# Will this change to a Trainium2 kernel pass its check?

The kernel runs 3 model parts in a row (bertl, olmo1, exaone) on the 8 cores of one Trainium2 chip. It is written with Tile and Bass and kept as a source tree under src/, which a build step joins into one file. The check builds it, runs it in the instruction-level simulator with the race detector on, and compares the outputs with a reference. The source before the change passes.

## The change

~~~diff
--- a/src/bertl/plan.py
+++ b/src/bertl/plan.py
@@ -14,7 +14,7 @@
     rows += [("b_wo", 147 * KB, (P, 1024), BF, "start", "b_out")]
     for i, n in enumerate(SPREAD):
         rows += [(f"b_{n}A", (183 + i) * KB, (P, 512), BF, "b_attend", "b_close"), (f"b_{n}B", 15 * KB + 512 * i, (P, 256), BF, "b_attend", "o_out")]
-    rows += [("b_vecA", 3 * KB, (2, 6, 512), BF, "start", "b_close"), ("b_vecB", 9 * KB, (4, 6, 256), BF, "start", "o_out")]
+    rows += [("b_vecA", 3 * KB, (2, 6, 512), BF, "start", "b_close"), ("b_vecB", 12 * KB, (4, 6, 256), BF, "start", "o_out")]
     rows += [("b_xo", 189 * KB, (96, 1024), BF, "start", "b_out")]
     rows += [(f"b_b{n}", 192 * KB + 32 * i, (P, 4 if n == "up" else 1), F32, "start", "b_down") for i, n in enumerate(("q", "k", "up"))]
     rows += [("b_bv", 192 * KB + 256, (P, P), BF, "start", "b_attend")]
@@ -33,6 +33,6 @@
         width = 512 if n == "A" else 256
         rows += [(f"b_x1t{n}", at, (P, width), BF, "b_out", "b_up"), (f"b_xg{n}", to * KB, (P, 8, width), BF, "b_out", "b_down")]
     for i, n in enumerate((*pieces("A"), *pieces("B"))):
-        rows += [(f"b_{x}{n}", (at + 2 * i) * KB, (P, 1024), BF, "b_attend", "o_out" if n in pieces("B") else "b_close") for x, at in (("s", 69), ("g", 81))]
+        rows += [(f"b_{x}{n}", (at + 2 * i) * KB, (P, 1024), BF, "b_attend", last) for x, at, last in (("s", 69, "o_enter"), ("g", 81, "o_out" if n in pieces("B") else "b_close"))]
     return rows
 
--- a/src/common/softmax.py
+++ b/src/common/softmax.py
@@ -40,9 +40,10 @@
         nc.vector.wait_ge(self.exped.sem, 2 * u + 2)
         with nc.allow_low_precision(reason="operand of a matmul with the identity"):
             self.recip.up(nc.vector.reciprocal(self.inv[:, u, :], self.sm[:, u % 2, 2:4]))
-    def turn(self, u):
+    def turn(self, u, wait=True):
         nc, m = self.k.nc, self.width(u)
-        nc.tensor.wait_ge(self.exped.sem, 2 * u + 2)
+        if wait:
+            nc.tensor.wait_ge(self.exped.sem, 2 * u + 2)
         if u >= 2:
             nc.tensor.wait_ge(*self.copied_at(u - 2))
         bank = self.tbank[u % len(self.tbank)][:].bitcast(BF)
--- a/src/exaone/keys.py
+++ b/src/exaone/keys.py
@@ -1,6 +1,6 @@
 from src.common.base import BF, P
 from src.common.order import end
-def run(k, lo, hi):
+def run(k, lo, hi, by_act=False):
     nc, t = k.nc, k.t
     flipped, by_ve, by_ac, freed = k.pe[0], k.ve[0], k.ac[0], {}
     banks = [k.bank[i] for i in (3, 0, 1, 2)]
@@ -14,7 +14,7 @@
                 ins = nc.tensor.transpose(bank[:, i * P : (i + 1) * P], src, t["ident"][:])
             made = flipped.up(ins)
             out = t[f"e_kT{u // 2}"][:, 2 * (u % 2) : 2 * (u % 2) + 2, :].rearrange("p b s -> p (b s)")
-            engine, copy, by = (nc.scalar, nc.scalar.copy, by_ac) if u % 2 else (nc.vector, nc.vector.tensor_copy, by_ve)
+            engine, copy, by = (nc.scalar, nc.scalar.copy, by_ac) if by_act or u % 2 else (nc.vector, nc.vector.tensor_copy, by_ve)
             engine.wait_ge(flipped.sem, made)
             freed[u] = by.sem, by.up(copy(out, bank))
             end(ends, by, t[f"e_kT{u // 2}"], banks[u % 4])
--- a/src/olmo1/attend.py
+++ b/src/olmo1/attend.py
@@ -12,7 +12,8 @@
         ins = nc.tensor.matmul(to[:, lo:m], t["ident"][:], t["causal"][:], start=False, stop=True)
     soft.scored.up(ins)
 def mix(k, soft, u, i, po, count):
-    k.nc.tensor.wait_ge(*soft.copied_at(u))
+    if soft:
+        k.nc.tensor.wait_ge(*soft.copied_at(u))
     for h in range(2):
         for j in range(i + 1):
             ins = k.nc.tensor.matmul(po[:, h, i % 2 * P : i % 2 * P + P], k.t["o_v"][:, j, h * P : (h + 1) * P], k.t["o_pT"][:, i % 2, h, j * P : (j + 1) * P], start=j == 0, stop=j == i, skip_group_check=True)
@@ -43,7 +44,6 @@
         nc.tensor.wait_ge(turned.sem, 6)
         score(k, soft, 0, 0)
         score(k, soft, 1, 1)
-        made.up(qkv.project(k, 1, 1, bank[5]))
         soft.turn(0)
         mix(k, soft, 0, 0, po, mixed)
         nc.tensor.wait_ge(*soft.copied_at(0))
@@ -55,9 +55,6 @@
                 ins = soft.spread(ro[:, h, u * P : (u + 1) * P], u, h)
         mixed.up(ins)
         mix(k, soft, 1, 1, po, mixed)
-        for v in range(2):
-            ins = qkv.values(k, 1, v, bank[7])
-        made.up(ins)
         for h in range(2):
             nc.vector.wait_ge(raw.sem, 3 + 2 * h)
             if h:
@@ -82,7 +79,7 @@
         soft.expo(1)
         nc.scalar.wait_ge(mixed.sem, 2)
         kept.up(nc.scalar.copy(t["o_r"][:], ro))
-        end(ends, made, t["o_ng"], *(t[f"o_raw{n}"] for n in "qkv"), t["swap"], bank[3], bank[5], bank[7])
+        end(ends, made, t["o_ng"], *(t[f"o_raw{n}"] for n in "qkv"), t["swap"], bank[3])
         end(ends, mixed, t["o_qk0"], t["o_qk1"], t["o_v"], t["o_p"], t["o_pT"], t["o_inv"], t["ident"], t["causal"])
         end(ends, soft.exped, *bank[0:2], t["o_sm"])
         end(ends, soft.copied, bank[4])
@@ -90,6 +87,14 @@
         end(ends, kept, bank[2])
         end(ends, turned, t["o_rope"], t["o_cst"])
         end(ends, scaled, t["o_mixT0"], t["o_r"], bank[6])
+def rest(k):
+    t, made = k.t, k.pe[3]
+    with k.section("o_rest") as ends:
+        made.up(qkv.project(k, 1, 1, k.bank[5]))
+        for v in range(2):
+            ins = qkv.values(k, 1, v, k.bank[7])
+        made.up(ins)
+        end(ends, made, t["o_ng"], *(t[f"o_raw{n}"] for n in "qkv"), k.bank[5], k.bank[7])
 def second(k):
     nc, t, bank = k.nc, k.t, k.bank
     made, raw, turned = k.pe[3], k.ac[3], k.ve[4]
@@ -107,38 +112,49 @@
         end(ends, made, t["swap"])
         end(ends, raw, t["o_v"], bank[7])
         end(ends, turned, t["o_rope"], t["o_cst"], t["o_qk0"], t["o_qk1"], bank[3], bank[5])
-def unit(k, i):
-    nc, t, bank = k.nc, k.t, k.bank
-    a, b, to = ((0, 1, 4), (3, 5, 7))[i - 2]
-    scores = [bank[j][:, 0 : (i + 1) * P].unsqueeze(1) for j in (a, b)]
-    last = i == 3
-    soft = Softmax(k, lambda u: (i + 1) * P, lambda u: scores, [bank[to]], t["o_p"], t["o_sm"], t["o_inv"][:, i - 2 : i - 1, :])
-    mixed, kept, scaled = k.pe[2], k.ac[1], k.ve[3]
-    po, ro = (bank[j][:].rearrange("p (h c) -> p h c", h=2) for j in (6, 2))
-    with k.section(f"o_unit{i}") as ends:
-        score(k, soft, 0, i)
-        soft.best(0)
-        soft.expo(0)
-        soft.inverse(0)
-        soft.turn(0)
-        copy(k, soft, 0, i)
-        if last:
-            nc.tensor.wait_ge(soft.recip.sem, 1)
-            for h in range(2):
-                for u in range(2):
-                    ins = k.nc.tensor.matmul(ro[:, h, u * P : (u + 1) * P], t["o_inv"][:, u, h : h + 1].to_broadcast([P, P]), t["ident"][:], start=True, stop=True, skip_group_check=True)
-            mixed.up(ins)
-            nc.scalar.wait_ge(mixed.sem, 1)
-            kept.up(nc.scalar.copy(t["o_r"][:], ro))
-            end(ends, kept, bank[2])
-        mix(k, soft, 0, i, po, mixed)
-        end(ends, mixed, t["o_qk0"], t["o_qk1"], t["o_v"], t["o_p"], t["o_pT"], t["ident"], t["causal"], *([t["o_inv"]] if last else [bank[6]]))
-        end(ends, soft.exped, bank[a], bank[b], t["o_sm"])
-        end(ends, soft.copied, bank[to])
-        end(ends, soft.recip, t["o_sm"], t["o_inv"])
-        if last:
-            nc.vector.wait_ge(kept.sem, 1)
-            nc.vector.wait_ge(mixed.sem, 2)
-            scale(k, 1, po, scaled)
-            end(ends, scaled, t["o_mixT1"], t["o_r"], bank[6])
+class Late:
+    def __init__(self, k, i):
+        self.k, self.i = k, i
+        self.a, self.b, self.to = ((0, 1, 4), (3, 5, 7))[i - 2]
+        scores = [k.bank[j][:, 0 : (i + 1) * P].unsqueeze(1) for j in (self.a, self.b)]
+        self.soft = Softmax(k, lambda u: (i + 1) * P, lambda u: scores, [k.bank[self.to]], k.t["o_p"], k.t["o_sm"], k.t["o_inv"][:, i - 2 : i - 1, :])
+        self.po, self.ro = (k.bank[j][:].rearrange("p (h c) -> p h c", h=2) for j in (6, 2))
+    def score(self):
+        k, t, soft = self.k, self.k.t, self.soft
+        with k.section(f"o_score{self.i}") as ends:
+            score(k, soft, 0, self.i)
+            soft.best(0)
+            soft.expo(0)
+            soft.inverse(0)
+            end(ends, soft.scored, t["o_qk0"], t["o_qk1"], t["ident"], t["causal"])
+            end(ends, soft.exped, k.bank[self.a], k.bank[self.b], t["o_p"], t["o_sm"])
+            end(ends, soft.recip, t["o_sm"], t["o_inv"])
+    def turn(self):
+        k, t, soft = self.k, self.k.t, self.soft
+        with k.section(f"o_turn{self.i}") as ends:
+            soft.turn(0, wait=False)
+            copy(k, soft, 0, self.i)
+            end(ends, soft.flipped, t["o_p"], t["ident"])
+            end(ends, soft.copied, t["o_pT"], k.bank[self.to])
+    def mix(self):
+        k, t, nc = self.k, self.k.t, self.k.nc
+        mixed, kept, scaled = k.pe[2], k.ac[1], k.ve[3]
+        last = self.i == 3
+        with k.section(f"o_mix{self.i}") as ends:
+            if last:
+                for h in range(2):
+                    for u in range(2):
+                        ins = nc.tensor.matmul(self.ro[:, h, u * P : (u + 1) * P], t["o_inv"][:, u, h : h + 1].to_broadcast([P, P]), t["ident"][:], start=True, stop=True, skip_group_check=True)
+                mixed.up(ins)
+                nc.scalar.wait_ge(mixed.sem, 1)
+                kept.up(nc.scalar.copy(t["o_r"][:], self.ro))
+                end(ends, kept, k.bank[2])
+                end(ends, mixed, t["o_inv"], t["ident"])
+            mix(k, None, 0, self.i, self.po, mixed)
+            end(ends, mixed, t["o_v"], t["o_pT"], k.bank[6])
+            if last:
+                nc.vector.wait_ge(kept.sem, 1)
+                nc.vector.wait_ge(mixed.sem, 2)
+                scale(k, 1, self.po, scaled)
+                end(ends, scaled, t["o_mixT1"], t["o_r"], k.bank[6])
 
--- a/src/olmo1/ffn.py
+++ b/src/olmo1/ffn.py
@@ -21,18 +21,18 @@
             acted.up(nc.scalar.activation(t["o_sgA"][:, j, :], k.bank[j % 4][:, 0:256], ACT.Silu))
         end(ends, made, *(t[f"o_wg{i}"] for i in range(8)), t["o_hgA"])
         end(ends, acted, t["o_sgA"], *(k.bank[j % 4] for j in range(lo, min(hi, lo + 4))))
-def ups(k, name):
+def ups(k, lo, hi):
     nc, t = k.nc, k.t
     made, done = k.pe[0], k.ve[0]
-    with k.section(f"o_ups{name}") as ends:
-        for j in range(8):
-            if j >= 4:
-                nc.tensor.wait_ge(done.sem, j - 3)
-            made.up(project(k, name, "u", j, k.bank[j % 4]))
-            nc.vector.wait_ge(made.sem, j + 1)
+    with k.section(f"o_ups{lo}") as ends:
+        for j in range(lo, hi):
+            if j >= lo + 4:
+                nc.tensor.wait_ge(done.sem, j - lo - 3)
+            made.up(project(k, "A", "u", j, k.bank[j % 4]))
+            nc.vector.wait_ge(made.sem, j - lo + 1)
             done.up(nc.vector.tensor_tensor(by_piece(t["o_hid"][:, j, :], 2), by_core(k.bank[j % 4][:, 0:256], 2), by_core(t["o_sgA"][:, j, :], 2), ALU.mult))
-        end(ends, made, t[f"o_hg{name}"], *(t[f"o_wu{i}"] for i in range(8)))
-        end(ends, done, t["o_sgA"], t["o_hid"], *k.bank[0:4])
+        end(ends, made, t["o_hgA"], *(t[f"o_wu{i}"] for i in range(8)))
+        end(ends, done, t["o_sgA"], t["o_hid"], *(k.bank[j % 4] for j in range(lo, min(hi, lo + 4))))
 def gate_up(k, name, lo, hi):
     nc, t = k.nc, k.t
     made = {"g": k.pe[0], "u": k.pe[1]}
--- a/src/olmo1/plan.py
+++ b/src/olmo1/plan.py
@@ -1,14 +1,14 @@
 from src.common.arena import KB
 from src.common.base import BF, F32, P
 def table():
-    rows = [(f"o_raw{n}", (131 + 8 * i) * KB, (P, 16, 256), BF, "b_up" if i else "b_out", "o_qkv") for i, n in enumerate("qkv")]
+    rows = [(f"o_raw{n}", at * KB, (P, 16, 256), BF, first, "o_qkv") for n, at, first in (("q", 155, "start"), ("k", 139, "b_up"), ("v", 147, "b_up"))]
     rows += [("o_fold", 163 * KB, (P, 4, 256), F32, "b_out", "b_down")]
-    rows += [(f"o_cs{i}", (12 + i) * KB, (P, 4, P), BF, "start", "o_enter") for i in range(2)]
-    rows += [("vec_a", 14 * KB, (P, 4, 4), BF, "start", "b_flip"), ("cols", 205 * KB + 512, (P, 16), F32, "b_flip", "b_down")]
+    rows += [(f"o_cs{i}", (9 + i) * KB, (P, 4, P), BF, "start", "o_enter") for i in range(2)]
+    rows += [("vec_a", 11 * KB, (P, 4, 4), BF, "start", "b_flip"), ("cols", 205 * KB + 512, (P, 16), F32, "b_flip", "b_down")]
     rows += [("o_cst", 194 * KB, (P, 2, 512), BF, "o_enter", "o_qkv")]
     rows += [("o_n0", 96 * KB, (P, 512), BF, "b_close", "o_enter"), ("o_nt", 97 * KB, (P, 512), BF, "b_close", "o_enter")]
     rows += [("o_ng", 175 * KB, (P, 8, 512), BF, "o_enter", "o_qkv")]
-    rows += [("o_rope", 3 * KB, (P, 4, 2, 256), BF, "o_qkv", "o_attend")]
+    rows += [("o_rope", 77 * KB, (P, 4, 2, 256), BF, "o_qkv", "o_attend")]
     rows += [(f"o_qk{h}", (188 + 2 * h) * KB, (P, 2, 512), BF, "o_qkv", "o_attend") for h in range(2)]
     rows += [("o_v", 192 * KB, (P, 4, 256), BF, "o_qkv", "o_attend")]
     rows += [("o_p", 184 * KB, (P, 2, 2, 512), BF, "o_attend", "o_attend"), ("o_pT", 163 * KB, (P, 2, 2, 512), BF, "o_attend", "o_attend")]
@@ -16,12 +16,12 @@
     rows += [("o_r", 201 * KB, (P, 2, 256), BF, "o_attend", "o_attend")]
     rows += [("o_sm", 205 * KB + 704, (P, 2, 4), F32, "o_attend", "o_attend"), ("o_inv", 205 * KB + 736, (P, 2, 2), BF, "o_attend", "o_attend")]
     rows += [("o_st0", 205 * KB + 768, (P, 12), F32, "b_close", "o_enter")]
-    rows += [("o_wo", 155 * KB, (P, 2, 2048), BF, "b_out", "o_out")]
-    for n, x, at in (("A", "s", (135, 139)), ("A", "g", (81, 85)), ("B", "s", (131, 151)), ("B", "g", (69, 73))):
+    rows += [("o_wo", 131 * KB, (P, 2, 2048), BF, "b_out", "o_out")]
+    for n, x, at in (("A", "s", (123, 127)), ("A", "g", (81, 85)), ("B", "s", (147, 151)), ("B", "g", (69, 73))):
         rows += [(f"o_{x}{n}{h}", at[h] * KB, (P, 2048), BF, "o_attend", "o_out") for h in range(2)]
     rows += [(f"o_wg{i}", (35 + 4 * i) * KB, (P, 2, 1024), BF, "o_qkv", "o_upB") for i in range(8)]
     rows += [(f"o_wu{i}", (67 + 4 * i) * KB, (P, 2, 1024), BF, "o_ffnA", "o_upB") for i in range(8)]
-    rows += [(f"o_wd{j}", (99 + 4 * j) * KB, (P, 2048), BF, "b_out", "o_downB") for j in range(8)]
+    rows += [(f"o_wd{j}", (99 + 4 * j) * KB, (P, 2048), BF, "o_out" if j < 6 else "o_ffnA", "o_downB") for j in range(8)]
     rows += [("o_gm", 183 * KB, (P, 512), BF, "o_attend", "o_out"), ("o_vec", 200 * KB, (4, 512), BF, "o_qkv", "o_out"), ("o_hid", 131 * KB, (P, 8, 256), BF, "o_ffnA", "o_downB")]
     rows += [("o_u", 196 * KB, (P, 512), F32, "o_out", "e_keys")]
     rows += [("o_sgA", 163 * KB, (P, 8, 256), BF, "o_ffnA", "o_ffnA")]
--- a/src/schedule.py
+++ b/src/schedule.py
@@ -31,7 +31,7 @@
     e_qkv.tables(k)
     b_loads.hidden(k, gate=(k.pe[2], 3))
     b_loads.own(k)
-    e_loads.past(k, "k", 0, 2)
+    o_loads.projections(k, "q")
     bridge(k, 7, 14)
     b_flip.run(k)
     out, got = ({n: [t[f"b_{x}{p}"] for p in pieces(n)] for n in "AB"} for x in "sg")
@@ -44,8 +44,7 @@
         o_tables.columns(k)
         b_out.spread(k, ("g_a", "b_a"))
         b_out.residual(k)
-        o_loads.projections(k, "q", gate=(k.pe[0], 1))
-        bridge(k, 5, 4)
+        bridge(k, 5, 8)
         b_out.add(k, "A")
         b_out.norm(k, "A", A)
         b_out.add(k, "B")
@@ -58,7 +57,6 @@
     o_fold.run(k, "q")
     bridge(k, 3, 6)
     o_loads.projections(k, "kv", gate=(k.pe[1], 1))
-    o_loads.output(k)
     with meeting(k, [*got["A"], *got["B"], t["o_ng"]], sems=4) as m:
         b_ffn.up(k, "A")
         for i in (0, 2):
@@ -66,8 +64,7 @@
             scatter(m, i // 2, got["A"][i : i + 2], out["A"][i : i + 2])
         b_ffn.up(k, "B")
         o_fold.run(k, "k")
-        e_loads.past(k, "k", 2, 4, gate=(k.pe[3], 1))
-        o_loads.hidden(k, "g", (0, 1))
+        o_loads.output(k, gate=(k.pe[3], 1))
         b_close.run(k, "A")
         b_ffn.down(k, "B", 0, 1)
         o_enter.norm(k)
@@ -78,47 +75,60 @@
     o_fold.run(k, "v")
     o_tables.run(k)
     o_enter.residual(k)
-    bridge(k, 7, 16)
+    bridge(k, 7, 24)
 def olmo1(k):
     t = k.t
     o_loads.gain(k)
-    o_loads.hidden(k, "g", range(2, 8), gate=(k.pe[3], 1))
+    e_loads.past(k, "k", 0, 4, gate=(k.pe[3], 1))
+    o_loads.hidden(k, "g", range(6))
     out, got = ({n: [t[f"o_{x}{n}{h}"] for h in range(2)] for n in "AB"} for x in "sg")
+    late = {i: o_attend.Late(k, i) for i in (2, 3)}
     with meeting(k, [*got["A"], *got["B"], t["o_hgA"]], sems=3) as m:
         o_attend.first(k)
         o_out.project(k, "A")
         scatter(m, 0, got["A"], out["A"])
+        o_attend.rest(k)
+        e_keys.run(k, 0, 2)
         o_attend.second(k)
-        o_attend.unit(k, 2)
+        e_keys.run(k, 2, 4)
+        late[2].score()
         o_out.spread(k)
-        o_loads.down(k, 0, 2, gate=(k.pe[1], 1))
+        o_loads.hidden(k, "g", (6, 7), gate=(k.pe[1], 1))
+        o_loads.down(k, 0, 1)
         o_out.add(k, "A")
         o_out.norm(k, "A")
         o_out.flip(k, "A")
         gather(m, 2, t["o_hgA"][:], t["o_htA"][:])
-        o_attend.unit(k, 3)
+        late[2].turn()
+        b_close.run(k, "B")
+        e_keys.run(k, 4, 6)
+        late[2].mix()
+        e_keys.run(k, 6, 8)
+        late[3].score()
+        o_ffn.gates(k, 0, 1)
+        late[3].turn()
+        o_ffn.gates(k, 1, 2)
+        late[3].mix()
+        o_ffn.gates(k, 2, 3)
         o_out.project(k, "B")
         scatter(m, 1, got["B"], out["B"])
     y0 = {n: k.nc.dram_tensor(f"y0{n}", [8, 128, g.width], BF) for n, g in GROUPS}
-    b_close.run(k, "B")
-    e_keys.run(k, 0, 8)
+    o_ffn.gates(k, 3, 7)
     e_attend.clear(k)
-    o_ffn.gates(k, 0, 3)
     o_out.add(k, "B")
     o_loads.hidden(k, "u", range(8))
-    o_loads.down(k, 2, 8)
+    o_loads.down(k, 1, 8)
     e_loads.queries(k)
     e_loads.past(k, "v", 0, 4)
     with meeting(k, [t["o_hgB"], *y0.values()]) as m:
-        o_ffn.gates(k, 3, 4)
+        o_ffn.gates(k, 7, 8)
         o_out.norm(k, "B")
-        o_ffn.gates(k, 4, 6)
+        o_ffn.ups(k, 0, 2)
         o_out.flip(k, "B")
-        o_ffn.gates(k, 6, 8)
         gather(m, 0, t["o_hgB"][:], t["o_htB"][:])
         for i, n in enumerate("AB"):
             gather(m, 1 + i, y0[n][:, :, :], t[f"b_y0{n}"][:])
-    o_ffn.ups(k, "A")
+        o_ffn.ups(k, 2, 8)
     store_y0(k, y0)
 def shares_of(k, name):
     return ([[k.t[f"o_d{x}{name}{h}{i}"] for h in range(2)] for i in range(3)] for x in "sg")
~~~

## Review

The diff splits o_attend's unit into Late.score, Late.turn and Late.mix, moves projections into rest, and drops three waits of the tensor engine (on exped, copied_at and recip). From the attend.py hunks: how does first order its increments, and which semaphores does it wait on?

~~~text
$ cat -n src/olmo1/attend.py | sed -n '1,80p'
1	from src.common.base import ACT, ALU, P
2	from src.common.order import after, end
3	from src.common.shares import by_core, by_piece
4	from src.common.softmax import Softmax
5	from src.olmo1 import qkv
6	def score(k, soft, u, i):
7	    nc, t = k.nc, k.t
8	    lo, m = i * P, (i + 1) * P
9	    for h in range(2):
10	        to, qk = soft.head(u, h), t[f"o_qk{h}"]
11	        nc.tensor.matmul(to, qk[:, 0, lo:m], qk[:, 1, 0:m], start=True, stop=False)
12	        ins = nc.tensor.matmul(to[:, lo:m], t["ident"][:], t["causal"][:], start=False, stop=True)
13	    soft.scored.up(ins)
14	def mix(k, soft, u, i, po, count):
15	    k.nc.tensor.wait_ge(*soft.copied_at(u))
16	    for h in range(2):
17	        for j in range(i + 1):
18	            ins = k.nc.tensor.matmul(po[:, h, i % 2 * P : i % 2 * P + P], k.t["o_v"][:, j, h * P : (h + 1) * P], k.t["o_pT"][:, i % 2, h, j * P : (j + 1) * P], start=j == 0, stop=j == i, skip_group_check=True)
19	    count.up(ins)
20	def copy(k, soft, u, i):
21	    soft.copy(u, k.t["o_pT"][:, i % 2, :, 0 : (i + 1) * P].rearrange("p h (j c) -> p h j c", c=P))
22	def scale(k, g, po, count):
23	    for h in range(2):
24	        count.up(k.nc.vector.tensor_tensor(by_piece(k.t[f"o_mixT{g}"][:, h, :], 2), by_core(po[:, h, :], 2), by_core(k.t["o_r"][:, h, :], 2), ALU.mult))
25	def first(k):
26	    nc, t, bank = k.nc, k.t, k.bank
27	    scores = [bank[u][:, 0 : 256 * (u + 1)].rearrange("p (h m) -> p h m", h=2) for u in range(2)]
28	    soft = Softmax(k, lambda u: (u + 1) * P, lambda u: scores[u : u + 1], [bank[4], bank[4]], t["o_p"], t["o_sm"], t["o_inv"])
29	    made, mixed = k.pe[3], k.pe[2]
30	    raw, kept = k.ac[3], k.ac[1]
31	    turned, scaled = k.ve[4], k.ve[3]
32	    po, ro = (bank[i][:].rearrange("p (h c) -> p h c", h=2) for i in (6, 2))
33	    with k.section("o_first") as ends:
34	        for h in range(2):
35	            made.up(qkv.project(k, 0, h, bank[h]))
36	        nc.tensor.wait_ge(raw.sem, 3)
37	        made.up(qkv.swap(k, bank[0], 0))
38	        qkv.values(k, 0, 0, bank[2])
39	        nc.tensor.wait_ge(raw.sem, 5)
40	        made.up(qkv.swap(k, bank[1], 1))
41	        made.up(qkv.values(k, 0, 1, bank[2]))
42	        made.up(qkv.project(k, 1, 0, bank[3]))
43	        nc.tensor.wait_ge(turned.sem, 6)
44	        score(k, soft, 0, 0)
45	        score(k, soft, 1, 1)
46	        made.up(qkv.project(k, 1, 1, bank[5]))
47	        soft.turn(0)
48	        mix(k, soft, 0, 0, po, mixed)
49	        nc.tensor.wait_ge(*soft.copied_at(0))
50	        soft.turn(1)
51	        nc.tensor.wait_ge(soft.recip.sem, 2)
52	        nc.tensor.wait_ge(raw.sem, 6)
53	        for h in range(2):
54	            for u in range(2):
55	                ins = soft.spread(ro[:, h, u * P : (u + 1) * P], u, h)
56	        mixed.up(ins)
57	        mix(k, soft, 1, 1, po, mixed)
58	        for v in range(2):
59	            ins = qkv.values(k, 1, v, bank[7])
60	        made.up(ins)
61	        for h in range(2):
62	            nc.vector.wait_ge(raw.sem, 3 + 2 * h)
63	            if h:
64	                after(nc.vector, turned)
65	            qkv.turn(k, 0, h, bank[h], h, turned, (made.sem, 3 + h))
66	        soft.best(0)
67	        soft.best(1)
68	        for u in range(2):
69	            soft.inverse(u)
70	            copy(k, soft, u, u)
71	        nc.vector.wait_ge(kept.sem, 1)
72	        nc.vector.wait_ge(mixed.sem, 3)
73	        scale(k, 0, po, scaled)
74	        raw.up(nc.scalar.activation(t["junk"][:], t["half"][:], ACT.Exp))
75	        end(ends, raw, t["junk"], t["half"])
76	        for h in range(2):
77	            nc.scalar.wait_ge(made.sem, 1 + h)
78	            qkv.keep(k, bank[h], h, raw)
79	        nc.scalar.wait_ge(made.sem, 5)
80	        raw.up(nc.scalar.copy(t["o_v"][:, 0:2, :], bank[2][:].rearrange("p (t c) -> p t c", t=2)))
~~~

First's increments are now: made reaches five at line 41 and six at line 42, and mixed goes to three; the made waits at lines 65, 77 and 79 stay within five. Line 42 fills bank 3 for second. From the same file: what does second wait for, and what does it end in bank 3, bank 5 and o_v?

~~~text
$ cat -n src/olmo1/attend.py | sed -n '80,145p'
80	        raw.up(nc.scalar.copy(t["o_v"][:, 0:2, :], bank[2][:].rearrange("p (t c) -> p t c", t=2)))
81	        soft.expo(0)
82	        soft.expo(1)
83	        nc.scalar.wait_ge(mixed.sem, 2)
84	        kept.up(nc.scalar.copy(t["o_r"][:], ro))
85	        end(ends, made, t["o_ng"], *(t[f"o_raw{n}"] for n in "qkv"), t["swap"], bank[3], bank[5], bank[7])
86	        end(ends, mixed, t["o_qk0"], t["o_qk1"], t["o_v"], t["o_p"], t["o_pT"], t["o_inv"], t["ident"], t["causal"])
87	        end(ends, soft.exped, *bank[0:2], t["o_sm"])
88	        end(ends, soft.copied, bank[4])
89	        end(ends, soft.recip, t["o_sm"])
90	        end(ends, kept, bank[2])
91	        end(ends, turned, t["o_rope"], t["o_cst"])
92	        end(ends, scaled, t["o_mixT0"], t["o_r"], bank[6])
93	def second(k):
94	    nc, t, bank = k.nc, k.t, k.bank
95	    made, raw, turned = k.pe[3], k.ac[3], k.ve[4]
96	    with k.section("o_second") as ends:
97	        for h in range(2):
98	            qkv.keep(k, bank[3 + 2 * h], h, raw)
99	            after(nc.tensor, raw)
100	            made.up(qkv.swap(k, bank[3 + 2 * h], h))
101	        raw.up(nc.scalar.copy(t["o_v"][:, 2:4, :], bank[7][:].rearrange("p (t c) -> p t c", t=2)))
102	        for h in range(2):
103	            nc.vector.wait_ge(raw.sem, 2 + 2 * h)
104	            if h:
105	                after(nc.vector, turned)
106	            qkv.turn(k, 1, h, bank[3 + 2 * h], h, turned, (made.sem, 1 + h))
107	        end(ends, made, t["swap"])
108	        end(ends, raw, t["o_v"], bank[7])
109	        end(ends, turned, t["o_rope"], t["o_cst"], t["o_qk0"], t["o_qk1"], bank[3], bank[5])
110	def unit(k, i):
111	    nc, t, bank = k.nc, k.t, k.bank
112	    a, b, to = ((0, 1, 4), (3, 5, 7))[i - 2]
113	    scores = [bank[j][:, 0 : (i + 1) * P].unsqueeze(1) for j in (a, b)]
114	    last = i == 3
115	    soft = Softmax(k, lambda u: (i + 1) * P, lambda u: scores, [bank[to]], t["o_p"], t["o_sm"], t["o_inv"][:, i - 2 : i - 1, :])
116	    mixed, kept, scaled = k.pe[2], k.ac[1], k.ve[3]
117	    po, ro = (bank[j][:].rearrange("p (h c) -> p h c", h=2) for j in (6, 2))
118	    with k.section(f"o_unit{i}") as ends:
119	        score(k, soft, 0, i)
120	        soft.best(0)
121	        soft.expo(0)
122	        soft.inverse(0)
123	        soft.turn(0)
124	        copy(k, soft, 0, i)
125	        if last:
126	            nc.tensor.wait_ge(soft.recip.sem, 1)
127	            for h in range(2):
128	                for u in range(2):
129	                    ins = k.nc.tensor.matmul(ro[:, h, u * P : (u + 1) * P], t["o_inv"][:, u, h : h + 1].to_broadcast([P, P]), t["ident"][:], start=True, stop=True, skip_group_check=True)
130	            mixed.up(ins)
131	            nc.scalar.wait_ge(mixed.sem, 1)
132	            kept.up(nc.scalar.copy(t["o_r"][:], ro))
133	            end(ends, kept, bank[2])
134	        mix(k, soft, 0, i, po, mixed)
135	        end(ends, mixed, t["o_qk0"], t["o_qk1"], t["o_v"], t["o_p"], t["o_pT"], t["ident"], t["causal"], *([t["o_inv"]] if last else [bank[6]]))
136	        end(ends, soft.exped, bank[a], bank[b], t["o_sm"])
137	        end(ends, soft.copied, bank[to])
138	        end(ends, soft.recip, t["o_sm"], t["o_inv"])
139	        if last:
140	            nc.vector.wait_ge(kept.sem, 1)
141	            nc.vector.wait_ge(mixed.sem, 2)
142	            scale(k, 1, po, scaled)
143	            end(ends, scaled, t["o_mixT1"], t["o_r"], bank[6])
~~~

Line 98 makes second read bank 3, bank 5 and line 101 bank 7, filled before at line 42 and in rest. The diff puts e_keys.run(k, 0, 2) between rest and second, and keys.py lists banks 3, 0, 1, 2. Which bank does each unit u write there, and what does it wait for?

~~~text
$ cat -n src/exaone/keys.py | sed -n '1,40p'
1	from src.common.base import BF, P
2	from src.common.order import end
3	def run(k, lo, hi):
4	    nc, t = k.nc, k.t
5	    flipped, by_ve, by_ac, freed = k.pe[0], k.ve[0], k.ac[0], {}
6	    banks = [k.bank[i] for i in (3, 0, 1, 2)]
7	    with k.section(f"e_keys{lo}") as ends:
8	        for u in range(lo, hi):
9	            bank = banks[u % 4][:].bitcast(BF)
10	            if u >= lo + 4:
11	                nc.tensor.wait_ge(*freed[u - 4])
12	            for i in range(8):
13	                src = t[f"e_kp{u // 2}"][:, 2 * (u % 2) + i // 4, 2 * (i % 4) : 2 * (i % 4) + 2, :].rearrange("p c e -> p (c e)")
14	                ins = nc.tensor.transpose(bank[:, i * P : (i + 1) * P], src, t["ident"][:])
15	            made = flipped.up(ins)
16	            out = t[f"e_kT{u // 2}"][:, 2 * (u % 2) : 2 * (u % 2) + 2, :].rearrange("p b s -> p (b s)")
17	            engine, copy, by = (nc.scalar, nc.scalar.copy, by_ac) if u % 2 else (nc.vector, nc.vector.tensor_copy, by_ve)
18	            engine.wait_ge(flipped.sem, made)
19	            freed[u] = by.sem, by.up(copy(out, bank))
20	            end(ends, by, t[f"e_kT{u // 2}"], banks[u % 4])
21	            end(ends, flipped, t[f"e_kp{u // 2}"])
22	        end(ends, flipped, t["ident"])
~~~

Unit u = 0 takes banks[0], which is bank 3, and line 14 writes its 1024 BF columns, the bank that second still has to read at line 98. Where are section, end() and the banks defined?

~~~text
$ grep -rnE 'def section|def end\(|def after|def meeting|def up\(|k\.bank =|self\.bank =|\.bank = |e_kp|e_kT|def past|def enter|phase\(' src
src/bertl/ffn.py:5:def up(k, name):
src/common/arena.py:9:        k.bank = [nc.alloc_psum_tensor(f"bank{i}", [P, 512], F32) for i in range(8)]
src/common/order.py:5:    def up(self, ins, by=1):
src/common/order.py:17:    def section(self, name):
src/common/order.py:28:def end(ends, count, *tensors, at=None):
src/common/order.py:30:def after(engine, count):
src/common/exchange.py:4:def meeting(k, recvs, stream=None, sems=None):
src/exaone/plan.py:5:    rows += [(f"e_kp{i}", (19 + 4 * i) * KB, (P, 4, 8, 64), BF, "b_up", "e_keys") for i in range(4)]
src/exaone/plan.py:6:    rows += [(f"e_kT{i}", (3 + 4 * i) * KB, (P, 4, 512), BF, "e_keys", "e_attend") for i in range(4)]
src/exaone/loads.py:4:def past(k, n, lo, hi, gate=None):
src/exaone/loads.py:28:def up(k, lo, hi, gate=None):
src/exaone/attend.py:37:                    nc.tensor.matmul(both[par][quad(c), :], qb[e, 4 * c + i, :], t[f"e_kT{c}"][e, i, :], start=i == 0, stop=i == 3)
src/exaone/attend.py:60:        end(ends, pe, qb, kn, *(t[f"e_kT{i}"] for i in range(4)))
src/exaone/qkv.py:18:def enter(k):
src/exaone/keys.py:13:                src = t[f"e_kp{u // 2}"][:, 2 * (u % 2) + i // 4, 2 * (i % 4) : 2 * (i % 4) + 2, :].rearrange("p c e -> p (c e)")
src/exaone/keys.py:16:            out = t[f"e_kT{u // 2}"][:, 2 * (u % 2) : 2 * (u % 2) + 2, :].rearrange("p b s -> p (b s)")
src/exaone/keys.py:20:            end(ends, by, t[f"e_kT{u // 2}"], banks[u % 4])
src/exaone/keys.py:21:            end(ends, flipped, t[f"e_kp{u // 2}"])
~~~

The banks are eight plain PSUM tensors from arena.py:9, and e_kT starts at 3 KB in exaone/plan.py:6. The result printed the heads of section and end alone, not their ordering. What do section, end and the semaphores do in order.py when a later section writes and reads a bank?

~~~text
$ cat -n src/common/order.py | sed -n '1,60p'
1	from contextlib import contextmanager
2	class Count:
3	    def __init__(self, tc, name):
4	        self.sem, self.n, self.past = tc.alloc_semaphore(name), 0, 0
5	    def up(self, ins, by=1):
6	        ins.then_inc(self.sem, by)
7	        self.n += by
8	        return self.n
9	class Kit:
10	    def __init__(self, tc, ins, outs):
11	        self.tc, self.nc, self.ins, self.outs = tc, tc.nc, ins, outs
12	        for name, n in (("pe", 4), ("ac", 4), ("ve", 5), ("po", 3)):
13	            setattr(self, name, [Count(tc, f"{name}{i}") for i in range(n)])
14	        self.counts = [*self.pe, *self.ac, *self.ve, *self.po]
15	        self.t = {}
16	    @contextmanager
17	    def section(self, name):
18	        for c in self.counts:
19	            c.past, c.n = c.past + c.n, 0
20	        ends, done = [], {}
21	        with self.tc.tile_critical(name=name, done=done):
22	            yield ends
23	            for c in self.counts:
24	                if c.n:
25	                    done[c.sem, c.n] = []
26	            for c, n, tensors in ends:
27	                done.setdefault((c.sem, n), []).extend(x[:] for x in tensors)
28	def end(ends, count, *tensors, at=None):
29	    ends.append((count, count.n if at is None else at, tensors))
30	def after(engine, count):
31	    engine.wait_ge(count.sem, count.n)
~~~

The earlier grep pointed to arena.py:9 for the banks. How does arena.py place the plan rows, and does it check the phase names of tiles that now share bytes, such as e_kT2 and b_vecB?

~~~text
$ cat -n src/common/arena.py | sed -n '1,60p'
1	from src.common.base import BF, F32, P
2	KB = 1024
3	SIZE = 207 * KB
4	class Arena:
5	    def __init__(self, k, stack):
6	        self.k, nc = k, k.nc
7	        stack.enter_context(nc.sbuf_tensor("arena", [P, SIZE // 4], F32))
8	        self.base, self.placed = nc.sbuf_base - SIZE, []
9	        k.bank = [nc.alloc_psum_tensor(f"bank{i}", [P, 512], F32) for i in range(8)]
10	    def place(self, table, life):
11	        for name, at, shape, dtype, first, last in table:
12	            size = (2 if dtype == BF else 4) * _product(shape[1:])
13	            a, b = life.index(first), life.index(last)
14	            assert at % 32 == 0 and at + size <= SIZE and a <= b, name
15	            for other, lo, hi, c, d in self.placed:
16	                assert at >= hi or at + size <= lo or a > d or b < c, f"{name} meets {other}"
17	            self.placed.append((name, at, at + size, a, b))
18	            self.k.t[name] = self.k.nc.alloc_sbuf_tensor_at(name, list(shape), dtype, offset=self.base + at)
19	def _product(shape):
20	    n = 1
21	    for s in shape:
22	        n *= s
23	    return n
~~~

In order.py lines 21 to 28 each section is one tile_critical whose done entries name the tensors, and arena.py line 16 asserts that tiles with shared bytes have disjoint phases. Where is the phase list life, and which phase comes first, e_keys or o_out?

~~~text
$ grep -rnE 'life|"e_keys"|LIFE|PHASES' src
src/olmo1/plan.py:26:    rows += [("o_u", 196 * KB, (P, 512), F32, "o_out", "e_keys")]
src/olmo1/plan.py:35:            (f"o_hg{n}", (184 if i else 167) * KB, (P, 8, 512), BF, "e_keys" if i else "o_out", "o_upB" if i else "o_ffnA"),
src/schedule.py:14:LIFE = ["start", "b_flip", "b_qkv", "b_attend", "b_out", "b_up", "b_down", "b_close", "o_enter", "o_qkv", "o_attend", "o_out", "e_keys"]
src/schedule.py:15:LIFE += ["o_ffnA", "o_closeA", "e_qkv", "e_attend", "e_flip", "e_mix", "e_out", "e_norm", "e_ffn", "e_close", "o_upB", "o_downB", "o_closeB", "end"]
src/schedule.py:18:        arena.place(table, LIFE)
src/common/arena.py:10:    def place(self, table, life):
src/common/arena.py:13:            a, b = life.index(first), life.index(last)
src/exaone/plan.py:5:    rows += [(f"e_kp{i}", (19 + 4 * i) * KB, (P, 4, 8, 64), BF, "b_up", "e_keys") for i in range(4)]
src/exaone/plan.py:6:    rows += [(f"e_kT{i}", (3 + 4 * i) * KB, (P, 4, 512), BF, "e_keys", "e_attend") for i in range(4)]
~~~

The first read showed that o_attend calls qkv.keep and qkv.project on the banks. What exactly does keep read from bank 3 and bank 5, and how much of bank 3 does project write?

~~~text
$ cat -n src/olmo1/qkv.py | sed -n '1,50p'
1	from src.common.base import ACT, ALU, P
2	from src.olmo1.config import SCALE
3	TILES = [(4 * q + b, b * 128 + q * 64) for b in range(4) for q in range(2)]
4	def project(k, g, h, bank):
5	    for i, n in enumerate("qk"):
6	        for j, (kt, at) in enumerate(TILES):
7	            w, x = k.t[f"o_raw{n}"][:, kt, 128 * h : 128 * h + 128], k.t["o_ng"][:, :, at + 32 * g : at + 32 * g + 32]
8	            ins = k.nc.tensor.matmul(bank[:, 256 * i : 256 * i + 256], w, x, start=not i and not j, stop=j == 7, skip_group_check=True)
9	    return ins
10	def values(k, g, v, bank):
11	    for j, (kt, at) in enumerate(TILES):
12	        for r in range(4):
13	            x = k.t["o_ng"][:, 4 * v + r, at + 32 * g : at + 32 * g + 32]
14	            to = bank[32 * r : 32 * r + 32, v * 256 : v * 256 + 256]
15	            ins = k.nc.tensor.matmul(to, x, k.t["o_rawv"][:, kt, :], start=not v and not j, stop=j == 7, skip_group_check=True)
16	    return ins
17	def keep(k, bank, ring, count):
18	    for i, scale in enumerate((SCALE, 1.0)):
19	        count.up(k.nc.scalar.activation(k.t["o_rope"][:, ring, i, :], bank[:, 256 * i : 256 * i + 256], ACT.Copy, scale=scale))
20	def swap(k, bank, ring):
21	    return k.nc.tensor.matmul(bank[:], k.t["swap"][:], k.t["o_rope"][:, ring, :, :].rearrange("p n c -> p (n c)"), start=True, stop=True)
22	def turn(k, g, h, bank, ring, count, swapped):
23	    nc, t = k.nc, k.t
24	    cos, sin = (t["o_cst"][:, i, 256 * g : 256 * g + 256].unsqueeze(1).to_broadcast([P, 2, 256]) for i in (0, 1))
25	    a, b = t["o_rope"][:, 2, :, :], t["o_rope"][:, 3, :, :]
26	    count.up(nc.vector.tensor_tensor(a, t["o_rope"][:, ring, :, :], cos, ALU.mult))
27	    nc.vector.wait_ge(*swapped)
28	    count.up(nc.vector.tensor_tensor(b, bank[:].rearrange("p (n c) -> p n c", n=2), sin, ALU.mult))
29	    nc.vector.wait_ge(count.sem, count.n)
30	    return count.up(nc.vector.tensor_tensor(t[f"o_qk{h}"][:, :, 256 * g : 256 * g + 256], a, b, ALU.add))
~~~

Keep reads bank 3 columns 0 to 511 at qkv.py line 19, and project wrote the same 512; LIFE puts e_keys after o_out, so e_kT at 3 KB and b_vecB do not meet. Which bertl tiles lie at 155 KB, 131 KB and 3 to 15 KB early?

~~~text
$ cat -n src/bertl/plan.py | sed -n '1,40p'
1	from src.bertl.config import GROUPS, SPREAD, pieces
2	from src.common.arena import KB
3	from src.common.base import BF, F32, P
4	def table():
5	    rows = [(f"b_x{i}", (99 + 2 * i) * KB, (P, 1024), BF, "start", "b_flip") for i in range(6)]
6	    rows += [(f"b_xt{b}", (111 + 6 * b) * KB, (P, 8, 384), BF, "b_flip", "b_attend") for b in range(2)]
7	    rows += [(f"b_w{n}", (123 + 2 * i) * KB, (P, 8, P), BF, "start", "b_attend") for i, n in enumerate("qkv")]
8	    for b in range(2):
9	        rows += [(f"b_{n}t{b}", 129 * KB + 768 * (2 * i + b), (P, 384), BF, "b_qkv", "b_attend") for i, n in enumerate("qk")]
10	        rows += [(f"b_v{b}", 132 * KB + 768 * b, (P, 3, P), BF, "b_qkv", "b_attend")]
11	        rows += [(f"b_r{b}", 145 * KB + 512 + 768 * b, (P, 384), BF, "b_attend", "b_attend")]
12	        rows += [(f"b_pT{b}", 136 * KB + 512 + 4608 * b, (P, 2, 3, 384), BF, "b_attend", "b_attend")]
13	    rows += [("b_p", 133 * KB + 512, (P, 2, 2, 384), BF, "b_attend", "b_attend"), ("b_sm", 192 * KB + 512, (P, 2, 4), F32, "b_attend", "b_attend"), ("b_inv", 192 * KB + 544, (P, 6, 2), BF, "b_attend", "b_attend")]
14	    rows += [("b_wo", 147 * KB, (P, 1024), BF, "start", "b_out")]
15	    for i, n in enumerate(SPREAD):
16	        rows += [(f"b_{n}A", (183 + i) * KB, (P, 512), BF, "b_attend", "b_close"), (f"b_{n}B", 15 * KB + 512 * i, (P, 256), BF, "b_attend", "o_out")]
17	    rows += [("b_vecA", 3 * KB, (2, 6, 512), BF, "start", "b_close"), ("b_vecB", 9 * KB, (4, 6, 256), BF, "start", "o_out")]
18	    rows += [("b_xo", 189 * KB, (96, 1024), BF, "start", "b_out")]
19	    rows += [(f"b_b{n}", 192 * KB + 32 * i, (P, 4 if n == "up" else 1), F32, "start", "b_down") for i, n in enumerate(("q", "k", "up"))]
20	    rows += [("b_bv", 192 * KB + 256, (P, P), BF, "start", "b_attend")]
21	    rows += [("b_mixT", 199 * KB + 512, (P, 6, P), BF, "b_attend", "b_out")]
22	    rows += [("b_wup", 35 * KB, (P, 8, 512), BF, "start", "b_down"), ("b_wdn", 43 * KB, (P, 4, 1024), BF, "start", "o_enter")]
23	    for n, g in GROUPS:
24	        a = n == "A"
25	        rows += [
26	            (f"b_z{n}", (195 if a else 17) * KB, (P, g.width), F32, "b_out", "b_close" if a else "o_out"),
27	            (f"b_hid{n}", (63 if a else 67) * KB, (P, 4, 8 * g.tok), BF, "b_up", "b_down" if a else "o_enter"),
28	            (f"b_x1{n}", 93 * KB + (0 if a else 1024), (P, g.width), BF, "b_out", "o_out"),
29	            (f"b_st{n}", 98 * KB + (0 if a else 64), (P, 12), F32, "b_out", "o_out"),
30	            (f"b_y0{n}", 204 * KB + (0 if a else 1024), (P, g.width), BF, "b_close", "o_out"),
31	        ]
32	    for n, at, to in (("A", 94 * KB + 512, 51), ("B", 95 * KB + 512, 59)):
33	        width = 512 if n == "A" else 256
34	        rows += [(f"b_x1t{n}", at, (P, width), BF, "b_out", "b_up"), (f"b_xg{n}", to * KB, (P, 8, width), BF, "b_out", "b_down")]
35	    for i, n in enumerate((*pieces("A"), *pieces("B"))):
36	        rows += [(f"b_{x}{n}", (at + 2 * i) * KB, (P, 1024), BF, "b_attend", "o_out" if n in pieces("B") else "b_close") for x, at in (("s", 69), ("g", 81))]
37	    return rows
~~~

From the diff's last file, which statements stand around the start of olmo1 in schedule.py, so that the order first, rest, e_keys, second can be placed against the loads and the meeting?

~~~text
$ cat -n src/schedule.py | sed -n '14,90p'
14	LIFE = ["start", "b_flip", "b_qkv", "b_attend", "b_out", "b_up", "b_down", "b_close", "o_enter", "o_qkv", "o_attend", "o_out", "e_keys"]
15	LIFE += ["o_ffnA", "o_closeA", "e_qkv", "e_attend", "e_flip", "e_mix", "e_out", "e_norm", "e_ffn", "e_close", "o_upB", "o_downB", "o_closeB", "end"]
16	def place(k, arena):
17	    for table in (consts.table("start", "end"), b_plan.table(), o_plan.table(), e_plan.table()):
18	        arena.place(table, LIFE)
19	def run(k):
20	    bertl(k)
21	    olmo1(k)
22	    group_b(k)
23	def bertl(k):
24	    t = k.t
25	    b_loads.first(k)
26	    k.stores = Stores(k)
27	    consts.make(k.nc, t)
28	    b_loads.vectors(k)
29	    o_loads.first(k)
30	    e_loads.first(k)
31	    e_qkv.tables(k)
32	    b_loads.hidden(k, gate=(k.pe[2], 3))
33	    b_loads.own(k)
34	    e_loads.past(k, "k", 0, 2)
35	    bridge(k, 7, 14)
36	    b_flip.run(k)
37	    out, got = ({n: [t[f"b_{x}{p}"] for p in pieces(n)] for n in "AB"} for x in "sg")
38	    with meeting(k, [*got["A"], *got["B"], t["b_xgA"], t["b_xgB"]], sems=4) as m:
39	        b_attend.run(k)
40	        b_out.project(k, "A")
41	        scatter(m, 0, got["A"], out["A"])
42	        b_out.project(k, "B")
43	        scatter(m, 1, got["B"], out["B"])
44	        o_tables.columns(k)
45	        b_out.spread(k, ("g_a", "b_a"))
46	        b_out.residual(k)
47	        o_loads.projections(k, "q", gate=(k.pe[0], 1))
48	        bridge(k, 5, 4)
49	        b_out.add(k, "A")
50	        b_out.norm(k, "A", A)
51	        b_out.add(k, "B")
52	        b_out.flip(k, "A", A)
53	        gather(m, 2, t["b_xgA"][:], t["b_x1tA"][:])
54	        b_out.norm(k, "B", B)
55	        b_out.flip(k, "B", B)
56	        gather(m, 3, t["b_xgB"][:], t["b_x1tB"][:])
57	    b_out.spread(k, ("g_m", "b_m"))
58	    o_fold.run(k, "q")
59	    bridge(k, 3, 6)
60	    o_loads.projections(k, "kv", gate=(k.pe[1], 1))
61	    o_loads.output(k)
62	    with meeting(k, [*got["A"], *got["B"], t["o_ng"]], sems=4) as m:
63	        b_ffn.up(k, "A")
64	        for i in (0, 2):
65	            b_ffn.down(k, "A", i, i + 2)
66	            scatter(m, i // 2, got["A"][i : i + 2], out["A"][i : i + 2])
67	        b_ffn.up(k, "B")
68	        o_fold.run(k, "k")
69	        e_loads.past(k, "k", 2, 4, gate=(k.pe[3], 1))
70	        o_loads.hidden(k, "g", (0, 1))
71	        b_close.run(k, "A")
72	        b_ffn.down(k, "B", 0, 1)
73	        o_enter.norm(k)
74	        b_ffn.down(k, "B", 1, 2)
75	        o_enter.flip(k)
76	        gather(m, 3, t["o_ng"][:], t["o_nt"][:])
77	        scatter(m, 2, got["B"], out["B"])
78	    o_fold.run(k, "v")
79	    o_tables.run(k)
80	    o_enter.residual(k)
81	    bridge(k, 7, 16)
82	def olmo1(k):
83	    t = k.t
84	    o_loads.gain(k)
85	    o_loads.hidden(k, "g", range(2, 8), gate=(k.pe[3], 1))
86	    out, got = ({n: [t[f"o_{x}{n}{h}"] for h in range(2)] for n in "AB"} for x in "sg")
87	    with meeting(k, [*got["A"], *got["B"], t["o_hgA"]], sems=3) as m:
88	        o_attend.first(k)
89	        o_out.project(k, "A")
90	        scatter(m, 0, got["A"], out["A"])
~~~

Schedule.py lines 87 to 90 put first ahead, and the diff adds rest and e_keys.run(k, 0, 2) before second; the bertl rows start no tile at 155 KB. From the Late class: which counts are scored, exped, recip, flipped and copied?

~~~text
$ cat -n src/common/softmax.py | sed -n '1,65p'
1	from src.common.base import ACT, ALU, BF, P, X
2	class Softmax:
3	    def __init__(self, k, width, scores, tbank, p, sm, inv, by_act=()):
4	        self.k, self.width, self.scores, self.tbank, self.p, self.sm, self.inv = k, width, scores, tbank, p, sm, inv
5	        self.max_at = {}
6	        self.scored, self.flipped = k.pe[0:2]
7	        self.maxed, self.recip, self.copied = k.ve[0:3]
8	        self.exped, self.copied_act = k.ac[0], k.ac[2]
9	        self.by_act = by_act
10	    def copied_at(self, u):
11	        n = sum(v in self.by_act for v in range(u + 1))
12	        return (self.copied_act.sem, n) if u in self.by_act else (self.copied.sem, u + 1 - n)
13	    def head(self, u, h):
14	        xs = self.scores(u)
15	        return xs[h % len(xs)][:, h // len(xs), :]
16	    def room(self, u):
17	        if u >= 2:
18	            self.k.nc.tensor.wait_ge(self.exped.sem, 2 * u - 2)
19	    def best(self, u):
20	        nc, h = self.k.nc, 0
21	        nc.vector.wait_ge(self.scored.sem, u + 1)
22	        if u >= 2:
23	            nc.vector.wait_ge(self.exped.sem, 2 * u - 2)
24	        for x in self.scores(u):
25	            n = x.shape[1]
26	            at = self.maxed.up(nc.vector.tensor_reduce(self.sm[:, u % 2, h : h + n], x, X, ALU.max, negate=True))
27	            self.max_at |= {(u, h + i): at for i in range(n)}
28	            h += n
29	    def expo(self, u):
30	        nc, m = self.k.nc, self.width(u)
31	        if u >= 2:
32	            nc.scalar.wait_ge(self.flipped.sem, u - 1)
33	            nc.scalar.wait_ge(self.recip.sem, u - 1)
34	        for h in range(2):
35	            nc.scalar.wait_ge(self.maxed.sem, self.max_at[u, h])
36	            sums = self.sm[:, u % 2, 2 + h : 3 + h]
37	            self.exped.up(nc.scalar.activation(self.p[:, u % 2, h, 0:m], self.head(u, h), ACT.Exp, bias=self.sm[:, u % 2, h : h + 1], scale=1.0, accum_out=sums))
38	    def inverse(self, u):
39	        nc = self.k.nc
40	        nc.vector.wait_ge(self.exped.sem, 2 * u + 2)
41	        with nc.allow_low_precision(reason="operand of a matmul with the identity"):
42	            self.recip.up(nc.vector.reciprocal(self.inv[:, u, :], self.sm[:, u % 2, 2:4]))
43	    def turn(self, u):
44	        nc, m = self.k.nc, self.width(u)
45	        nc.tensor.wait_ge(self.exped.sem, 2 * u + 2)
46	        if u >= 2:
47	            nc.tensor.wait_ge(*self.copied_at(u - 2))
48	        bank = self.tbank[u % len(self.tbank)][:].bitcast(BF)
49	        for h in range(2):
50	            for j in range(0, m, P):
51	                ins = nc.tensor.transpose(bank[:, h * m + j : h * m + j + P], self.p[:, u % 2, h, j : j + P], self.k.t["ident"][:])
52	        self.flipped.up(ins)
53	    def copy(self, u, out):
54	        nc, m = self.k.nc, self.width(u)
55	        src = self.tbank[u % len(self.tbank)][:].bitcast(BF)[:, 0 : 2 * m].rearrange("p (h j c) -> p h j c", h=2, c=P)
56	        if u in self.by_act:
57	            nc.scalar.wait_ge(self.flipped.sem, u + 1)
58	            self.copied_act.up(nc.scalar.copy(out, src))
59	        else:
60	            nc.vector.wait_ge(self.flipped.sem, u + 1)
61	            self.copied.up(nc.vector.tensor_copy(out, src))
62	    def spread(self, out, u, h):
63	        lhs = self.inv[:, u, h : h + 1].to_broadcast([P, out.shape[0]])
64	        return self.k.nc.tensor.matmul(out, lhs, self.k.t["ident"][:], start=True, stop=True, skip_group_check=True)
~~~

The diff starts o_rawq at 155 KB in phase start and moves other rows; the arena.py line 16 assertion would refuse an overlap in bytes with a tile whose phases meet those of o_rawq. Which rows of the exaone plan could share those bytes, and in which phases?

~~~text
$ grep -rnE 'rows (\+)?= \[|KB, |\* KB' src/exaone/plan.py
4:    rows = [("e_g", 2048, (P, 64), BF, "start", "b_flip"), ("e_cs", 2176, (P, 2, 32), BF, "start", "b_flip"), ("e_tab", 206 * KB + 512, (P, 2, 64), F32, "start", "e_qkv")]
5:    rows += [(f"e_kp{i}", (19 + 4 * i) * KB, (P, 4, 8, 64), BF, "b_up", "e_keys") for i in range(4)]
6:    rows += [(f"e_kT{i}", (3 + 4 * i) * KB, (P, 4, 512), BF, "e_keys", "e_attend") for i in range(4)]
7:    rows += [(f"e_vp{i}", (19 + 4 * i) * KB, (P, 4, 8, 64), BF, "o_ffnA", "e_mix") for i in range(4)]
8:    rows += [(f"e_w{n}", at * KB, (P, 16, m), BF, "o_ffnA", "e_qkv") for n, at, m in (("q", 151, 256), ("k", 159, 64), ("v", 161, 64))]
9:    rows += [(f"e_wo{i}", (192 + 4 * i) * KB, (P, 2048), BF, "o_ffnA", "e_out") for i in range(2)]
10:    rows += [("e_wg", 135 * KB, (P, 16, 512), BF, "e_qkv", "e_ffn"), *((f"e_wu{i}", (151 + 4 * i if i < 3 else 19) * KB, (P, 4, 512), BF, "e_attend" if i < 3 else "e_out", "e_ffn") for i in range(4))]
11:    rows += [(f"e_wd{i}", (3 + 4 * i) * KB, (P, 2048), BF, "e_flip", "e_close") for i in range(4)]
12:    rows += [("e_xr", 167 * KB, (P, 4, 512), BF, "o_closeA", "e_qkv"), ("e_parts0", 171 * KB, (P, 4, 512), BF, "o_closeA", "e_norm"), ("e_parts1", 167 * KB, (P, 4, 512), BF, "e_ffn", "e_close")]
13:    rows += [("e_x1", 175 * KB, (P, 512), F32, "e_qkv", "e_close"), ("e_y", 179 * KB, (P, 512), F32, "e_out", "e_close"), ("e_part", 181 * KB, (P, 512), BF, "e_out", "e_close")]
14:    rows += [(f"e_g{n}", (182 + i) * KB, (P, 512), BF, "o_closeA", "e_close") for i, n in enumerate("am")]
15:    rows += [("e_qb", 200 * KB, (P, 16, 32), BF, "o_ffnA", "e_attend"), ("e_xT", 201 * KB, (P, 17, 16), BF, "o_ffnA", "e_qkv")]
16:    rows += [("e_mT", 201 * KB + 544, (P, 2, 32), BF, "o_ffnA", "e_out"), ("e_hid", 201 * KB + 672, (P, 4, 32), BF, "o_ffnA", "e_close")]
17:    rows += [("e_kn", 201 * KB + 928, (P, 16), BF, "e_attend", "e_attend"), ("e_rs", 201 * KB + 960, (P, 2), F32, "e_qkv", "e_qkv")]
18:    rows += [("e_u", 202 * KB, (P, 2, 64), F32, "e_qkv", "e_qkv"), ("e_v", 202 * KB + 512, (P, 2, 64), F32, "e_qkv", "e_qkv"), ("e_qd", 203 * KB, (P, 2, 2, 64), BF, "e_qkv", "e_attend")]
19:    rows += [("e_vn", 203 * KB + 512, (16, 64), BF, "e_qkv", "e_mix"), ("e_sm", 203 * KB + 640, (P, 8), F32, "e_attend", "e_mix"), ("e_pnm", 203 * KB + 672, (P, 16), BF, "e_attend", "e_flip")]
20:    rows += [("e_pn", 203 * KB + 704, (16, P), BF, "e_flip", "e_mix"), *((f"e_p{i}", (204 - 39 * i) * KB, (P, 4, P), BF, "e_attend", "e_flip") for i in range(2))]
21:    rows += [("e_pT", 179 * KB, (P, 2, 4, P), BF, "e_flip", "e_mix"), ("e_m", 181 * KB, (P, 256), BF, "e_mix", "e_mix")]
22:    rows += [("e_xb", 165 * KB, (P, 512), BF, "e_out", "e_close"), ("e_x1h", 166 * KB, (P, 256), BF, "e_norm", "e_ffn")]
23:    rows += [("e_sg", 166 * KB + 512, (P, 4, 16), BF, "e_ffn", "e_ffn"), ("e_ss", 166 * KB + 640, (P, 2), F32, "e_out", "e_close")]
~~~

Softmax's counts match the ends of Late (scored, exped, recip, flipped, copied), so the dropped waits rest on section ordering, likely enough but its lowering was not read. The exaone rows showed no early tile near 155 KB; the consts table was not read. Does the check end in wrong outputs?

## Verdict

1. The change moves the head 1 key-query projection of group 1 and the group 1 values into rest, splits unit into Late.score, turn and mix, moves tiles, and places e_keys.run(k, 0, 2) between rest and second.
2. Bank 3: attend.py:42 in first writes the head 0 projection of group 1 there. Its first reader is keep in second (attend.py:98, qkv.py:19), columns 0 to 511. Before, o_out.project and scatter stood between them, and e_keys.run came after the whole meeting.
3. Now unit u = 0 takes banks[0], which is bank 3 (keys.py:6 and 9), and its eight transposes write all 1024 BF columns (keys.py:12-14). The diff leaves that list unchanged and rest writes banks 5 and 7. Keep then reads transposed keys, so group 1 of o_qk0 is wrong.
4. Sections are tile_criticals that name bank 3 at their ends (keys.py:20, attend.py:85), so the accesses are likely ordered: no race, and the bank is written. Pairs of BF values read as F32 are likely finite.
5. Late: the tensor engine's waits on exped, copied_at and recip fall away across sections; the ends name o_p, o_pT and banks. The lowering was not read, so this stays open with low weight.
6. Memory: b_vecB at 12 to 15 KB ends in o_out, before e_keys in LIFE; the bertl and exaone rows leave 155 KB free early. The consts table was not read; open, low weight.
7. Step 3 weighs most: the build and the run likely finish with wrong outputs.

Forecast: wrong values.

## The check

~~~text
tile_stack_bertl_olmo1_exaone.py: 41 modules, 1759 lines
Relative error of output 0 in the simulator: 3.572e-03
Relative error of output 1 in the simulator: 1.938e-01
Relative error of output 2 in the simulator: 9.200e-03
E   AssertionError: relative error 1.937807e-01 > 2e-2 in output 1
E   assert 0.19378073832870768 < 0.02
1 failed
~~~

## Finding the cause

Output 1 alone exceeds its limit, at 0.194; outputs 0 and 2 pass, so the K transposes themselves are likely good. From the e_keys hunk, a likely cure is another bank for unit 0. Which lines of src/olmo1 use each PSUM bank?

~~~text
$ grep -rnE 'bank\[|banks\b' src/olmo1
src/olmo1/tables.py:13:        bank = k.bank[1][:].bitcast(BF)
src/olmo1/tables.py:16:                ins = nc.tensor.transpose(bank[:, (4 * i + b) * P : (4 * i + b + 1) * P], t[f"o_cs{i}"][:, b, :], t["ident"][:])
src/olmo1/tables.py:19:        nc.vector.tensor_copy(cst[:, 0, :], bank[:, 0:512])
src/olmo1/tables.py:20:        nc.vector.tensor_scalar(cst[0:64, 1, :], bank[0:64, 512:1024], -1.0, None, ALU.mult)
src/olmo1/tables.py:21:        ve.up(nc.vector.tensor_copy(cst[64:128, 1, :], bank[64:128, 512:1024]))
src/olmo1/tables.py:23:        end(ends, ve, cst, k.bank[1])
src/olmo1/close.py:12:    bank, rows = k.bank[7 if name == "A" else 4], rows_of(parts)
src/olmo1/close.py:19:        ve.up(nc.vector.tensor_tensor(target(k, name, parts[0])[rows, :], bank[rows, :], t[f"o_x1{name}"][rows, :], ALU.add))
src/olmo1/enter.py:9:        mean, rstd = rows.stats(k, y[:], ENTRY, t["o_st0"][:], k.bank[2], EPS)
src/olmo1/enter.py:12:        end(ends, ve, y, n0, t["o_st0"], k.bank[2], t["eps6"])
src/olmo1/enter.py:18:        rows.flip(k, t["o_nt"], t["o_n0"][:], [k.bank[5], k.bank[6]], 512, step=4)
src/olmo1/enter.py:19:        end(ends, ve, t["o_nt"], k.bank[5], k.bank[6])
src/olmo1/ffn.py:10:        ins = k.nc.tensor.matmul(bank[:, 0:256], w, k.t[f"o_hg{name}"][:, :, at : at + 32], start=i == 0, stop=i == 15)
src/olmo1/ffn.py:19:            made.up(project(k, "A", "g", j, k.bank[j % 4]))
src/olmo1/ffn.py:21:            acted.up(nc.scalar.activation(t["o_sgA"][:, j, :], k.bank[j % 4][:, 0:256], ACT.Silu))
src/olmo1/ffn.py:23:        end(ends, acted, t["o_sgA"], *(k.bank[j % 4] for j in range(lo, min(hi, lo + 4))))
src/olmo1/ffn.py:31:            made.up(project(k, "A", "u", j, k.bank[j % 4]))
src/olmo1/ffn.py:33:            done.up(nc.vector.tensor_tensor(by_piece(t["o_hid"][:, j, :], 2), by_core(k.bank[j % 4][:, 0:256], 2), by_core(t["o_sgA"][:, j, :], 2), ALU.mult))
src/olmo1/ffn.py:35:        end(ends, done, t["o_sgA"], t["o_hid"], *(k.bank[j % 4] for j in range(lo, min(hi, lo + 4))))
src/olmo1/ffn.py:45:            bank, free = k.bank[u % 4], (acted, done)[u % 2]
src/olmo1/ffn.py:54:                acted.up(nc.scalar.activation(sg[:, j % 2, :], bank[:, 0:256], ACT.Silu))
src/olmo1/ffn.py:59:                done.up(nc.vector.tensor_tensor(by_piece(hid[:, j, :], 2), by_core(bank[:, 0:256], 2), by_core(sg[:, j % 2, :], 2), ALU.mult))
src/olmo1/ffn.py:64:            end(ends, acted if n == "g" else done, sg, *(k.bank[b] for m, b in used if m == n))
src/olmo1/ffn.py:74:    shares.make(k, f"o_down{name}{part}", jobs, (t["o_hid"], *(t[f"o_wd{j}"] for j in range(8))), k.bank[0:4])
src/olmo1/attend.py:28:    scores = [bank[u][:, 0 : 256 * (u + 1)].rearrange("p (h m) -> p h m", h=2) for u in range(2)]
src/olmo1/attend.py:29:    soft = Softmax(k, lambda u: (u + 1) * P, lambda u: scores[u : u + 1], [bank[4], bank[4]], t["o_p"], t["o_sm"], t["o_inv"])
src/olmo1/attend.py:33:    po, ro = (bank[i][:].rearrange("p (h c) -> p h c", h=2) for i in (6, 2))
src/olmo1/attend.py:36:            made.up(qkv.project(k, 0, h, bank[h]))
src/olmo1/attend.py:38:        made.up(qkv.swap(k, bank[0], 0))
src/olmo1/attend.py:39:        qkv.values(k, 0, 0, bank[2])
src/olmo1/attend.py:41:        made.up(qkv.swap(k, bank[1], 1))
src/olmo1/attend.py:42:        made.up(qkv.values(k, 0, 1, bank[2]))
src/olmo1/attend.py:43:        made.up(qkv.project(k, 1, 0, bank[3]))
src/olmo1/attend.py:62:            qkv.turn(k, 0, h, bank[h], h, turned, (made.sem, 3 + h))
src/olmo1/attend.py:75:            qkv.keep(k, bank[h], h, raw)
src/olmo1/attend.py:77:        raw.up(nc.scalar.copy(t["o_v"][:, 0:2, :], bank[2][:].rearrange("p (t c) -> p t c", t=2)))
src/olmo1/attend.py:82:        end(ends, made, t["o_ng"], *(t[f"o_raw{n}"] for n in "qkv"), t["swap"], bank[3])
src/olmo1/attend.py:84:        end(ends, soft.exped, *bank[0:2], t["o_sm"])
src/olmo1/attend.py:85:        end(ends, soft.copied, bank[4])
src/olmo1/attend.py:87:        end(ends, kept, bank[2])
(72 lines in all)
~~~

The changed olmo1 order calls o_out.project, spread, add, norm and flip around the key units. In olmo1/out.py, which banks does each write and read?

~~~text
$ cat -n src/olmo1/out.py | sed -n '1,75p'
1	from src.common import rows, shares, vectors
2	from src.common.order import after, end
3	from src.olmo1.config import EPS, G
4	BANKS = {"A": (0, 1, 2, 5), "B": (6, 4, 7, 5)}
5	def project(k, name):
6	    t, jobs, mix = k.t, [], k.t[f"o_mixT{'AB'.index(name)}"]
7	    for h in range(2):
8	        xs = [mix[:, i, h * 128 : h * 128 + 128] for i in range(2)]
9	        jobs += [(t[f"o_s{name}{h}"], slice(c, c + 512), xs, [t["o_wo"][:, i, c : c + 512] for i in range(2)]) for c in range(0, 2048, 512)]
10	    banks = [k.bank[i] for i in ((0, 1, 2, 4) if name == "A" else (3, 4, 5, 7))]
11	    shares.make(k, f"o_project{name}", jobs, (mix, t["o_wo"]), banks)
12	def add(k, name):
13	    nc, t, made = k.nc, k.t, k.pe[1]
14	    bank, got = k.bank[BANKS[name][0]], [t[f"o_g{name}{h}"] for h in range(2)]
15	    with k.section(f"o_add{name}") as ends:
16	        nc.tensor.matmul(bank[:], t["ident"][:], t[f"o_yd{name}"][:], start=True, stop=False, skip_group_check=True)
17	        made.up(shares.add(k, bank, G.tok, range(4), G.width, got, begun=True)[1])
18	        end(ends, made, bank, t["ident"], t["sel16"], t[f"o_yd{name}"], *got)
19	def spread(k):
20	    vectors.spread(k, "o_spread", [(k.t["o_gm"], k.t["o_vec"], k.t["o_vec"][:], G.parts)], (7,))
21	def norm(k, name):
22	    nc, t = k.nc, k.t
23	    ve, kept = k.ve[3], k.ac[3]
24	    bank, sbank = (k.bank[i] for i in BANKS[name][:2])
25	    x1, h2, tmp = (t[f"o_{n}{name}"] for n in ("x1", "h2", "st"))
26	    with k.section(f"o_norm{name}") as ends:
27	        mean, rstd = rows.stats(k, bank[:], G, tmp[:], sbank, EPS)
28	        rows.apply(k, h2[:], bank[:], mean, rstd, t["o_gm"][:], None, t["o_u"][:])
29	        after(nc.scalar, ve)
30	        kept.up(nc.scalar.copy(x1[:], bank[:]))
31	        end(ends, ve, h2, tmp, sbank, t["o_u"], t["o_gm"], t["eps6"])
32	        end(ends, kept, x1, bank)
33	        end(ends, k.pe[3], t["mean4"])
34	        end(ends, k.po[2], t["half"])
35	def flip(k, name):
36	    t, ve = k.t, k.ve[3]
37	    flips, out = [k.bank[i] for i in BANKS[name][2:]], t[f"o_ht{name}"]
38	    with k.section(f"o_flip{name}") as ends:
39	        rows.flip(k, out, t[f"o_h2{name}"][:], flips, 512, step=4)
40	        end(ends, ve, out, *flips)
41	        end(ends, k.pe[3], t[f"o_h2{name}"], t["ident"])
~~~

The diff moves b_close.run(k, "B") between late[2].turn and e_keys.run(k, 4, 6). Which banks does the bertl code write and read, in b_close and in its feed-forward part above all?

~~~text
$ grep -rnE 'bank\[|banks\b' src/bertl
src/bertl/flip.py:5:        ins = k.nc.tensor.transpose(bank[:, kt * P : (kt + 1) * P], k.t[f"b_x{i}"][:, kt::8], k.t["ident"][:])
src/bertl/flip.py:14:            bank = k.bank[i][:].bitcast(BF)
src/bertl/flip.py:24:        end(ends, by_ve, t["b_xt0"], k.bank[0], k.bank[2])
src/bertl/flip.py:25:        end(ends, by_ac, t["b_xt0"], k.bank[1])
src/bertl/close.py:7:    bank, sbank = (k.bank[i] for i in ((0, 1) if name == "A" else (3, 4)))
src/bertl/close.py:11:        nc.tensor.matmul(bank[:, 0 : g.width], t["ident"][:], t[f"b_x1{name}"][:], start=True, stop=False, skip_group_check=True)
src/bertl/close.py:15:        rowz = bank[:, 0 : g.width]
src/bertl/ffn.py:13:                ins = nc.tensor.matmul(k.bank[j][:, 0:n], t["b_wup"][:, kt, j::4], xg[:, :, at : at + g.tok], start=i == 0, stop=i == len(tiles) - 1)
src/bertl/ffn.py:18:            done.up(nc.scalar.activation(shares.by_piece(hid[:, j, :], g.tok // 16), shares.by_core(k.bank[j][:, 0:n], g.tok // 16), ACT.Gelu_apprx_tanh, bias=t["b_bup"][:, j : j + 1], scale=1.0))
src/bertl/ffn.py:19:        end(ends, done, hid, t["b_bup"], *k.bank[0:4])
src/bertl/ffn.py:27:    banks = [k.bank[i] for i in ((4, 5, 6, 7) if name == "A" else (3, 4, 7))]
src/bertl/ffn.py:28:    shares.make(k, f"b_down{name}{lo}", jobs, (t["b_wdn"], hid), banks, by_act=name == "B")
src/bertl/attend.py:10:        ins = k.nc.tensor.matmul(bank[:, 0:384], k.t[f"b_w{w}"][:, kt, :], k.t[f"b_xt{b}"][:, kt, :], start=kt == 0, stop=kt == 7)
src/bertl/attend.py:15:            ins = k.nc.tensor.matmul(bank[:, i * P : (i + 1) * P], k.t[f"b_xt{b}"][:, kt, i * P : (i + 1) * P], k.t["b_wv"][:, kt, :], start=kt == 0, stop=kt == 7)
src/bertl/attend.py:19:    soft = Softmax(k, lambda u: 384, lambda u: [b[:, 0:384].unsqueeze(1) for b in bank[1 + u % 2 * 2 : 3 + u % 2 * 2]], [bank[0], bank[7]], t["b_p"], t["b_sm"], t["b_inv"], by_act=(1, 3))
src/bertl/attend.py:25:    po, ro = (bank[5], bank[1]), (bank[6], bank[2])
src/bertl/attend.py:30:            fill(k, bank[1 + u % 2 * 2], 1)
src/bertl/attend.py:47:        made.up(project(k, "q", 0, bank[5]))
src/bertl/attend.py:48:        made.up(project(k, "k", 0, bank[6]))
src/bertl/attend.py:49:        made.up(flip(k, 3, bank[0][:].bitcast(BF)))
src/bertl/attend.py:54:        made.up(flip(k, 4, bank[5][:].bitcast(BF)))
src/bertl/attend.py:55:        made.up(flip(k, 5, bank[6][:].bitcast(BF)))
src/bertl/attend.py:56:        made.up(values(k, 0, bank[7]))
src/bertl/attend.py:62:        made.up(project(k, "q", 1, bank[6]))
src/bertl/attend.py:65:        made.up(project(k, "k", 1, bank[5]))
src/bertl/attend.py:71:        made.up(values(k, 1, bank[6]))
src/bertl/attend.py:83:            out_ve.up(nc.vector.tensor_scalar(t[f"b_qt{b}"][:], bank[6 if b else 5][:, 0:384], t["b_bq"][:], 0.125, ALU.add, ALU.mult))
src/bertl/attend.py:86:            out_ve.up(nc.vector.tensor_tensor(t[f"b_v{b}"][:], bank[6 if b else 7][:, 0:384].rearrange("p (i c) -> p i c", i=3), t["b_bv"][:].unsqueeze(1).to_broadcast([P, 3, P]), ALU.add))
src/bertl/attend.py:100:        keep_x(nc.vector, nc.vector.tensor_copy, out_ve, 3, bank[0])
src/bertl/attend.py:103:        keep_x(nc.vector, nc.vector.tensor_copy, out_ve, 5, bank[6])
src/bertl/attend.py:125:            out_ac.up(nc.scalar.activation(t[f"b_kt{b}"][:], bank[5 if b else 6][:, 0:384], ACT.Identity, bias=t["b_bk"][:], scale=1.0))
src/bertl/attend.py:130:        keep_x(nc.scalar, nc.scalar.copy, out_ac, 4, bank[5])
src/bertl/attend.py:143:        end(ends, out_ac, t["b_bk"], bank[2], bank[6])
src/bertl/attend.py:145:        end(ends, soft.copied, bank[0], bank[7])
src/bertl/attend.py:146:        end(ends, soft.copied_act, bank[0], bank[7])
src/bertl/attend.py:147:        end(ends, soft.exped, bank[3], bank[4], t["b_sm"])
src/bertl/attend.py:149:        end(ends, k.ve[4], t["b_mixT"], t["b_r0"], t["b_r1"], bank[1], bank[5])
src/bertl/out.py:9:            bank, own = k.bank[BANKS[name][0]], slice(0, 64) if name == "A" else slice(64, 96)
src/bertl/out.py:11:                nc.tensor.matmul(bank[q * g.tok : (q + 1) * g.tok, 0 : g.width], t["ident"][own, own], t["b_xo"][own, q * g.width : (q + 1) * g.width], start=True, stop=False, skip_group_check=True)
src/bertl/out.py:20:    shares.make(k, f"b_project{name}", jobs, (t["b_mixT"], t["b_wo"]), [k.bank[i] for i in (1, 2, 3, 7)])
(44 lines in all)
~~~

The schedule hunk shows o_attend.rest, the key units and second in one order, and src/ now holds it. On which lines of the changed schedule do e_keys, second, rest, gates, bridge and the Late steps stand?

~~~text
$ grep -rnE 'e_keys|o_attend|late\[|gates|bridge|o_out\.|b_close' src/schedule.py
1:from src.bertl import attend as b_attend, close as b_close, ffn as b_ffn, flip as b_flip, loads as b_loads, out as b_out
8:from src.common.warm import bridge
9:from src.exaone import attend as e_attend, ffn as e_ffn, keys as e_keys, loads as e_loads, out as e_out
11:from src.olmo1 import attend as o_attend, close as o_close, enter as o_enter, ffn as o_ffn, fold as o_fold, loads as o_loads, out as o_out
14:LIFE = ["start", "b_flip", "b_qkv", "b_attend", "b_out", "b_up", "b_down", "b_close", "o_enter", "o_qkv", "o_attend", "o_out", "e_keys"]
35:    bridge(k, 7, 14)
47:        bridge(k, 5, 8)
58:    bridge(k, 3, 6)
68:        b_close.run(k, "A")
78:    bridge(k, 7, 24)
85:    late = {i: o_attend.Late(k, i) for i in (2, 3)}
87:        o_attend.first(k)
88:        o_out.project(k, "A")
90:        o_attend.rest(k)
91:        e_keys.run(k, 0, 2)
92:        o_attend.second(k)
93:        e_keys.run(k, 2, 4)
94:        late[2].score()
95:        o_out.spread(k)
98:        o_out.add(k, "A")
99:        o_out.norm(k, "A")
100:        o_out.flip(k, "A")
102:        late[2].turn()
103:        b_close.run(k, "B")
104:        e_keys.run(k, 4, 6)
105:        late[2].mix()
106:        e_keys.run(k, 6, 8)
107:        late[3].score()
108:        o_ffn.gates(k, 0, 1)
109:        late[3].turn()
110:        o_ffn.gates(k, 1, 2)
111:        late[3].mix()
112:        o_ffn.gates(k, 2, 3)
113:        o_out.project(k, "B")
116:    o_ffn.gates(k, 3, 7)
118:    o_out.add(k, "B")
124:        o_ffn.gates(k, 7, 8)
125:        o_out.norm(k, "B")
127:        o_out.flip(k, "B")
~~~

Bank 4 serves project A (out.py:10), b_close B (close.py:7 in the bertl list) and Late 2's transposes (the Late class in the diff); the olmo1 list is cut at 40 of 72 lines. By the diff, banks 3, 5 and 7 carry group 1 from first and rest to second. Does output 1 fall below 2e-2 when the key units take bank 4 in place of bank 3?

The message names output 1 with a relative error of 0.194 against 0.02. In o_attend.first, line 43 of the changed attend.py leaves the head 0 query and key projection of group 1 in bank 3, and second is the section that copies it out with keep. Line 91 of schedule.py, new in the change, runs e_keys.run(k, 0, 2) ahead of second at line 92. Unit 0 takes banks[0] in keys.py, which is bank 3, and its eight transposes fill the whole bank. Section ordering puts the sections in that order without a race, so keep then copies transposed keys into o_rope, and the group 1 half of o_qk0 is wrong in queries and keys. In the old order the keys ran after the attention had ended.

~~~diff
--- a/src/exaone/keys.py
+++ b/src/exaone/keys.py
@@ -3,7 +3,7 @@
 def run(k, lo, hi, by_act=False):
     nc, t = k.nc, k.t
     flipped, by_ve, by_ac, freed = k.pe[0], k.ve[0], k.ac[0], {}
-    banks = [k.bank[i] for i in (3, 0, 1, 2)]
+    banks = [k.bank[i] for i in (4, 0, 1, 2)]
     with k.section(f"e_keys{lo}") as ends:
         for u in range(lo, hi):
             bank = banks[u % 4][:].bitcast(BF)
~~~

The check likely passes: output 1 returns to an error below 2e-2, and outputs 0 and 2 stay near 3.6e-3 and 9.2e-3. Bank 4 holds nothing live at units 0 and 4, since project A, Late 2's copy and b_close B have likely drained it, so no race or deadlock is expected.

~~~text
tile_stack_bertl_olmo1_exaone.py: 41 modules, 1759 lines
Relative error of output 0 in the simulator: 3.572e-03
Relative error of output 1 in the simulator: 6.363e-03
Relative error of output 2 in the simulator: 9.200e-03
1 passed
~~~

## Why

In src/olmo1/attend.py, first writes the head 0 query and key projection of group 1 into bank 3, and second copies it out with keep. The change runs e_keys.run(k, 0, 2) between them. Unit 0 there takes banks[0] in src/exaone/keys.py, bank 3, and its eight transposes cover all 1024 BF columns, so keep reads transposed keys. The changed kernel failed on output 1 alone, with a relative error of 0.194. With bank 4 in that list instead, and nothing else altered, the error was 6.363e-03 and the check passed. The patch moves units 0 and 4 together, so the runs do not isolate unit 0. Output 1 was right where no key unit wrote bank 3 between first and second, and wrong where one did.

Read before the verdict: src/olmo1/attend.py:1-80, src/olmo1/attend.py:80-145, src/exaone/keys.py:1-40, src/common/order.py:1-60, src/common/arena.py:1-60, src/olmo1/qkv.py:1-50, src/bertl/plan.py:1-40, src/schedule.py:14-90, src/common/softmax.py:1-65.
